# Will this change to a Trainium2 kernel pass its check?

The kernel runs 3 model parts in a row (internvit, dcn, santa) on the 8 cores of one Trainium2 chip. It is written with Tile and Bass and kept as a source tree under src/, which a build step joins into one file. The check builds it, runs it in the instruction-level simulator with the race detector on, and compares the outputs with a reference. The source before the change passes.

## The change

~~~diff
--- a/src/internvit/ln1.py
+++ b/src/internvit/ln1.py
@@ -2,6 +2,7 @@
 from src.internvit import config as cfg
 from src.common.types import ACT, ALU, LOG_EXP, P
 DVE_COPIES = (3, 6)
+EARLY = 4
 def statistics(k, v):
     nc, ins, c = k.nc, k.ins, k.c
     with k.flows.section("vit_statistics") as f:
@@ -12,6 +13,9 @@
         f.finish(e, v.pk0, v.vrow)
         for b, n in enumerate("qkv"):
             f.finish(f.load(f.sp, k.sems.w[b], v.wraw[:, b], ins[cfg.N + "w_" + n].rearrange("(k p) c -> p k c", p=P)), v.wraw)
+        v.loaded = [x_load(k, f, v, b) for b in range(EARLY)]
+        for b in range(EARLY):
+            f.finish(v.loaded[b], v.xs)
         for i in range(2):
             own = f.load(f.sp, k.sems.own[1], v.xo[64 * i : 64 * i + 64, :], ins[cfg.N + "x"][bass.ds(k.spid * cfg.OWN + cfg.HALF * i, cfg.OWN), :])
         f.finish(own, v.xo)
@@ -36,11 +40,13 @@
     p = f.dve.tick(nc.vector.memset(v.ka[64:128, :, :], 0.0))
     f.dve.wait(p)
     f.finish(f.dve.tick(nc.vector.memset(v.ka[64:65, :, :], 1.0)), v.ka)
+def x_load(k, f, v, b):
+    return f.load(f.sp, k.sems.x[b], v.xs[:, b, :], k.ins[cfg.N + "x"][b * P : (b + 1) * P, :])
 def xs_loads(k, f, v):
     f.dve.tick(k.nc.vector.tensor_copy(v.mrs[:], v.mrall[:]))
     there = (f.dve.sem, f.dve.n, f.dve.section)
     f.sp.wait(there)
-    v.loaded = [f.load(f.sp, k.sems.x[b], v.xs[:, b, :], k.ins[cfg.N + "x"][b * P : (b + 1) * P, :]) for b in range(8)]
+    v.loaded += [x_load(k, f, v, b) for b in range(EARLY, 8)]
     f.dve.wait(there)
 class Norm1:
     def __init__(self, k, f, v, banks):
--- a/src/internvit/mlp.py
+++ b/src/internvit/mlp.py
@@ -1,13 +1,14 @@
 from src.internvit import config as cfg
 from src.internvit.feed import Up, down
 from src.internvit.norm2 import Half
+from src.common.pe import warm
 from src.common.types import ALU, GELU, wide
 def first(k, v, m):
     nc, pp = k.nc, k.arena.pp
     with k.flows.section("vit_mlp_a") as f:
         b = Half(k, f, v, m, "B", pp[3][:, 1, 0:128], f.pool)
         o = b.project(pp[3][:, 0, :].rearrange("p (k q) -> p k q", k=8))
-        k.stream.issue(f, "sd2", o)
+        k.stream.issue(f, "sd1", o)
         f.finish(o, v.gotB, k.stream.slot("wo0"), k.stream.slot("wo1"))
         b.residual()
         up = Up(k, f, m, "A")
@@ -42,13 +43,14 @@
         f.pool.wait(up.done[3])
         f.finish(f.pool.tick(k.nc.gpsimd.memset(flag[:], 1.0)), flag)
         d = down(k, f, m, pp[3], up.out, range(8))
+        warm(k, pp[2][:, 0, :], 20)
+        f.end(pp[2], k.c.ones, lanes=("pe",))
         f.finish(d, m.hid, pp[3], *(k.stream.slot(f"down{j}") for j in range(2)))
         f.finish(up.done[3], m.hB, *(k.stream.slot(f"up{j}") for j in range(4)))
         f.finish(up.out[3], k.late.cols, pp[0], pp[1])
 def second_down(k, m):
     with k.flows.section("vit_down_b") as f:
         done = down(k, f, m, k.arena.pp[3], None, range(8, 16))
-        k.stream.issue(f, "sd3", done)
         share(k, f, m, "B", k.arena.pp[3], done, None, 2)
 def share(k, f, m, h, pair, done, carried, first):
     nc = k.nc
--- a/src/santa/down.py
+++ b/src/santa/down.py
@@ -8,6 +8,7 @@
         f.pe.wait(free.get(n - 4))
         for j in range(8):
             f.pe.wait(hid[j])
+            k.stream.ready(f.pe, f"sd{j // 2}")
             ins = nc.tensor.matmul(bank, w[j // 2][:, j % 2, m * P : (m + 1) * P], s.hid[:, j, :], start=j == 0, stop=j == 7)
         z = f.pe.tick(ins)
         part = (s.part0, s.part1)[i]
@@ -18,20 +19,17 @@
         if core >= 6:
             f.finish(free[n], part)
     return z, (free[14], free[15])
-def reduce(k, s, d):
-    nc, pp = k.nc, k.arena.pp
-    with k.flows.section("santa_reduce") as f:
+def reduce(k, s, d, i):
+    nc, pp, got = k.nc, k.arena.pp, (s.got0, s.got1)[i]
+    with k.flows.section(f"santa_reduce{i}") as f:
         for b, (n, y2) in enumerate(((128, s.y2a), (64, s.y2b))):
-            t, bank = slice(b * P, b * P + n), pp[b]
-            for i, got in enumerate((s.got0, s.got1)):
-                o = bank[:n, i, 0:P]
-                for r in range(8):
-                    nc.tensor.matmul(o, got[:, r, t], k.c.ident[:], start=r == 0, stop=False)
-                ins = nc.tensor.matmul(o, d.y1T[:, i, t], k.c.ident[:], start=False, stop=True)
-            z = f.pe.tick(ins)
+            t, o = slice(b * P, b * P + n), pp[i][:n, b, 0:P]
+            for r in range(8):
+                nc.tensor.matmul(o, got[:, r, t], k.c.ident[:], start=r == 0, stop=False)
+            z = f.pe.tick(nc.tensor.matmul(o, d.y1T[:, i, t], k.c.ident[:], start=False, stop=True))
             f.dve.wait(z)
-            m = f.dve.tick(nc.vector.tensor_add(y2[:n, :].rearrange("p (i c) -> p i c", i=2), bank[:n, :, 0:P], s.bd[:n, :].rearrange("p (i c) -> p i c", i=2)))
-            f.finish(m, y2, bank)
-        f.finish(m, s.bd)
-        f.finish(z, s.got0, s.got1, d.y1T, k.c.ident)
+            m = f.dve.tick(nc.vector.tensor_add(y2[:n, i, :], o, s.bd[:n, i * P : (i + 1) * P]))
+            f.finish(m, y2)
+        f.finish(m, s.bd, pp[i])
+        f.finish(z, got, d.y1T, k.c.ident)
 
--- a/src/santa/mlp.py
+++ b/src/santa/mlp.py
@@ -6,11 +6,12 @@
     with k.flows.section("santa_mlp") as f:
         rows = spread(k, f, s, pp[2])
         warm(k, pp[3][:, 1, :], 16)
-        norm = Norm(k, f, s, rows)
+        norm = Norm(k, f, s, rows, pp[2])
         hid = up(k, f, s, norm, [pp[i // 2][:, i % 2, :].rearrange("p (m q) -> p m q", m=2) for i in range(4)])
-        f.sp.wait(norm.h[3])
+        k.stream.issue(f, "sd3", norm.h[1])
+        f.pe.wait(norm.last)
         z, last = down(k, f, s, hid, [pp[2 + i // 2][:, i % 2, :] for i in range(4)])
-        f.finish(hid[-1], pp[0], pp[1], s.tt, s.mr, s.mv, s.rs, s.yall, s.st3all, k.tail.cols, k.c.eps5, k.c.ones)
+        f.finish(hid[-1], pp[0], pp[1], s.tt, s.mv, s.rs, s.yall, s.st3all, k.tail.cols, k.c.eps5, k.c.ones)
         f.finish(last[0], pp[2], pp[3])
         f.finish(last[1], pp[2], pp[3])
         f.finish(z, s.hid, s.h, k.c.identf, *(k.stream.slot(f"s{n}{j}") for n in "ud" for j in range(4)))
--- a/src/santa/plan.py
+++ b/src/santa/plan.py
@@ -2,8 +2,8 @@
 PLACES = {
     "part0": ([8, 192], BF16, 51200),
     "part1": ([8, 192], BF16, 54272),
-    "y2a": ([256], BF16, 57344),
-    "y2b": ([256], BF16, 57856),
+    "y2a": ([2, 128], BF16, 57344),
+    "y2b": ([2, 128], BF16, 57856),
     "bd": ([256], BF16, 72640),
 }
 OVER_UP = {
@@ -13,7 +13,6 @@
     "st3all": ([8, 3, 6], F32, 12288),
     "tt": ([4, 192], F32, 16384),
     "h": ([16, 192], BF16, 19456),
-    "mr": ([2, 192], F32, 25600),
     "hid": ([8, 192], BF16, 27136),
     "mv": ([3, 2], F32, 30208),
     "rs": ([3], F32, 30240),
@@ -21,5 +20,5 @@
 ROWS_Y0A = {"y0a": ([4, 1024], BF16, 0)}
 ROWS_Y0B = {"every0": ([8, 512], BF16, 0)}
 ROWS_Y1 = {"every1": ([8, 4, 256], BF16, 0)}
-ROWS_Y2 = {"every2": ([8, 256], BF16, 0), "every3": ([8, 256], BF16, 4096)}
+ROWS_Y2 = {f"every2{h}{i}": ([8, 128], BF16, 2048 * (2 * i + "ab".index(h))) for i in range(2) for h in "ab"}
 
--- a/src/santa/up.py
+++ b/src/santa/up.py
@@ -15,19 +15,17 @@
         for b in range(3):
             col = s.mv[:, b, 0:1] if i == 0 else s.rs[:, b : b + 1]
             ins = nc.tensor.matmul(bank[:, i, 64 * b : 64 * b + 64], col.broadcast_to([P, P]), c.identf[:, 1::2], start=b == 0, stop=b == 2, skip_group_check=True)
-    m = f.pe.tick(ins)
-    f.dve.wait(m)
-    return f.dve.tick(nc.vector.tensor_copy(s.mr[:], bank[:, :, 0:192]))
+    return f.pe.tick(ins)
 class Norm:
-    def __init__(self, k, f, s, spread):
-        self.k, self.f, self.s, self.spread, self.h = k, f, s, spread, {}
+    def __init__(self, k, f, s, spread, rows):
+        self.k, self.f, self.s, self.spread, self.rows, self.h = k, f, s, spread, rows, {}
     def block(self, j):
         k, f, s, nc = self.k, self.f, self.s, self.k.nc
         t = s.tt[:, j % 4, :]
         f.dve.wait(self.spread, self.h.get(j - 4))
-        m = f.dve.tick(nc.vector.tensor_tensor(t, s.yall[:, j // 2, j % 2, :], s.mr[:, 0, :], ALU.subtract))
+        m = f.dve.tick(nc.vector.tensor_tensor(t, s.yall[:, j // 2, j % 2, :], self.rows[:, 0, 0:192], ALU.subtract))
         f.dve.wait(m)
-        m = f.dve.tick(nc.vector.tensor_tensor(t, t, s.mr[:, 1, :], ALU.mult))
+        m = self.last = f.dve.tick(nc.vector.tensor_tensor(t, t, self.rows[:, 1, 0:192], ALU.mult))
         f.act.wait(m)
         self.h[j] = f.act.tick(nc.scalar.activation(s.h[:, j, :], t, ACT.Identity, bias=k.tail.col(cfg.N + "b_m", j), scale=k.tail.col(cfg.N + "g_m", j)))
 def up(k, f, s, norm, banks):
--- a/src/schedule.py
+++ b/src/schedule.py
@@ -31,7 +31,7 @@
     k.tail = Pack(k, dcn.COLUMNS + santa.COLUMNS, d.pk2, d.cols2)
     k.pid, k.spid = k.nc.vector.partition_id(), k.nc.sync.partition_id()
     return v, m, d, s
-def store(k, s, i):
+def store(k, s, i, part=0):
     o = k.outs[i]
     rows = lambda out, in_: k.nc.sync.dma_start(out=out, in_=in_, cond=k.spid == 0)
     if i == 0:
@@ -42,10 +42,10 @@
         for b in range(4):
             rows(o.rearrange("(b p) (r c) -> b p r c", p=P, r=8)[b], s.every1[:, :, b, :])
     else:
-        rows(o[0:P, :].rearrange("p (r c) -> p r c", r=8), s.every2[:])
-        rows(o[P:192, :].rearrange("p (r c) -> p r c", r=8), s.every3[0:64])
+        for h, a, n in (("a", 0, P), ("b", P, 64)):
+            rows(o[a : a + n, :].rearrange("p (r m c) -> m p r c", r=8, m=2)[part], getattr(s, f"every2{h}{part}")[0:n])
 def arrivals(v, m, d, s):
-    return [v.mrall, v.gotA, v.gotB, *(getattr(m, n + h) for n in "hg" for h in "AB"), d.yT, d.flags, d.x1allA, d.d2gotA, d.x1allB, d.d2gotB, d.stallA, d.stallB, d.h2allA, d.h2allB, s.st3all, s.yall, s.every0, s.every1, s.got0, s.got1, s.every2, s.every3]
+    return [v.mrall, v.gotA, v.gotB, *(getattr(m, n + h) for n in "hg" for h in "AB"), d.yT, d.flags, d.x1allA, d.d2gotA, d.x1allB, d.d2gotB, d.stallA, d.stallB, d.h2allA, d.h2allB, s.st3all, s.yall, s.every0, s.every1, s.got0, s.got1, *(getattr(s, f"every2{h}{i}") for i in range(2) for h in "ab")]
 def pair(line, out, mine):
     line.landed(line.to_sibling(out, mine), out)
 def run(k):
@@ -73,12 +73,12 @@
             line.landed(line.swap(getattr(d, "d2got" + h)[:], getattr(d, "d2p" + h)[:], "R p s c -> s p R c"), getattr(d, "d2got" + h)[:])
         vmlp.second_down(k, m)
         pair(line, m.gB[:], m.sB[:])
-        vmlp.total(k, m, "B")
         cross1.run(k, d)
         for h in "AB":
             for n, pattern in (("stall", "R p b c -> S p R b c"), ("h2all", "R p c -> S p R c")):
                 t, src = getattr(d, n + h), getattr(d, n[:2] + h)
                 line.landed(line.gather(t[:], src[:], pattern), t[:])
+        vmlp.total(k, m, "B")
         finish.run(k, d, m, s)
         line.landed(line.gather(s.st3all[:], d.st3[:], "R p b c -> S p R b c"), s.st3all[:])
         line.landed(line.gather(s.yall[:], d.y1T[:], "R p m t -> S p R m t"), s.yall[:])
@@ -87,10 +87,12 @@
         smlp.run(k, s)
         store(k, s, 0)
         store(k, s, 1)
-        line.landed(line.swap(s.got0[:], s.part0[:], "R p s t -> s p R t"), s.got0[:])
-        line.landed(line.swap(s.got1[:], s.part1[:], "R p s t -> s p R t"), s.got1[:])
-        reduce(k, s, d)
-        line.to_first(lambda r: s.every2[:, r], s.y2a[:], s.every2)
-        line.to_first(lambda r: s.every3[0:64, r], s.y2b[0:64], s.every3)
-        store(k, s, 2)
+        for i, (got, part) in enumerate(((s.got0, s.part0), (s.got1, s.part1))):
+            line.landed(line.swap(got[:], part[:], "R p s t -> s p R t"), got[:])
+            reduce(k, s, d, i)
+            for h, n, y2 in (("a", P, s.y2a), ("b", 64, s.y2b)):
+                every = getattr(s, f"every2{h}{i}")
+                line.to_first(lambda r: every[0:n, r], y2[0:n, i], every)
+        for i in range(2):
+            store(k, s, 2, i)
 
~~~

## Review

The diff ends the stream issue of mlp.first at sd1 instead of sd2, moves the issue up to sd3 into src/santa/mlp.py, and adds a ready wait in src/santa/down.py. Where is the stream defined, and where does every issue, ready and slot of it stand in src/?

~~~text
$ grep -rnE 'stream|"sd|sd\{' src
src/internvit/norm2.py:15:        w = [k.stream.view("wo0"), k.stream.view("wo1")]
src/internvit/feed.py:10:        w = [k.stream.view(f"up{g // 2 * 2 + i}") for i in range(2)]
src/internvit/feed.py:26:        w = k.stream.view(f"down{j // 4}")
src/internvit/mlp.py:10:        k.stream.issue(f, "sd2", o)
src/internvit/mlp.py:11:        f.finish(o, v.gotB, k.stream.slot("wo0"), k.stream.slot("wo1"))
src/internvit/mlp.py:26:        f.finish(up.done[3], m.hA, *(k.stream.slot(f"up{j}") for j in range(4)))
src/internvit/mlp.py:45:        f.finish(d, m.hid, pp[3], *(k.stream.slot(f"down{j}") for j in range(2)))
src/internvit/mlp.py:46:        f.finish(up.done[3], m.hB, *(k.stream.slot(f"up{j}") for j in range(4)))
src/internvit/mlp.py:51:        k.stream.issue(f, "sd3", done)
src/internvit/mlp.py:64:    f.finish(done, m.hid, *(k.stream.slot(f"down{j}") for j in range(first, 4)))
src/internvit/half_b.py:38:        f.finish(o, k.stream.slot("wo0"), k.stream.slot("wo1"))
src/internvit/enter.py:11:        k.stream.issue(f, "su0")
src/schedule.py:21:    k.stream.plan(vit.loads(ins) + dcn.loads(ins) + santa.loads(ins), [*range(19), 0, 1, 6])
src/dcn/cross0.py:22:        m = product(k, f, self.z[0], k.stream.view("c0"), self.rhs, 8)
src/dcn/cross0.py:33:        m = product(k, f, self.z[1], k.stream.view("d1"), self.rhs, 8)
src/dcn/cross0.py:40:        w = k.stream.view("d23", 0)
src/dcn/cross0.py:75:        f.finish(b.hidden, d.yT, k.stream.slot("c0"), k.stream.slot("d1"))
src/dcn/cross0.py:76:        f.finish(b.shared, k.stream.slot("d23"), k.c.ident)
src/dcn/finish.py:35:        w3 = k.stream.view("d23", 1)
src/dcn/finish.py:62:        f.finish(z, d.h2allA, d.h2allB, k.stream.slot("d23"))
src/dcn/weights.py:6:        w = k.stream.view(key)
src/dcn/weights.py:7:        k.stream.ready(f.dve, key)
src/dcn/weights.py:9:        f.finish(m, k.stream.slot(key))
src/dcn/cross1.py:11:            z = product(k, f, z1, k.stream.view("c1"), lambda j: x1all[:, j // 2, j % 2, :], 16)
src/dcn/cross1.py:43:        f.finish(z, k.stream.slot("c1"))
src/common/kernel.py:5:from src.common.stream import Stream
src/common/kernel.py:13:        self.stream = Stream(self.tc, self.arena)
src/santa/down.py:4:    w = [k.stream.view(f"sd{j}") for j in range(4)]
src/santa/config.py:8:    return out + [(f"sd{j}", [(rows("w_down")[:, 2 * j : 2 * j + 2, :], (2, 2048))]) for j in range(4)]
src/santa/mlp.py:16:        f.finish(z, s.hid, s.h, k.c.identf, *(k.stream.slot(f"s{n}{j}") for n in "ud" for j in range(4)))
src/santa/up.py:35:    w = [k.stream.view(f"su{j}") for j in range(4)]
~~~

The grep printed each stream use: the plan at src/schedule.py:21 has places range(19), 0, 1, 6, and issue calls stand in enter.py:11 and mlp.py:10 and 51. Next is src/common/stream.py, for what issue, ready and plan do: which loads does an issue launch, and which wait does it place?

~~~text
$ cat -n src/common/stream.py | sed -n '1,60p'
1	class Stream:
2	    def __init__(self, tc, arena):
3	        self.arena = arena
4	        self.sems = [tc.alloc_semaphore(f"slot_{i}") for i in range(len(arena.ring))]
5	        self.keys, self.loads, self.slots, self.marks = [], {}, {}, {}
6	        self.next = 0
7	    def plan(self, loads, slots):
8	        for (key, parts), slot in zip(loads, slots, strict=True):
9	            self.keys.append(key)
10	            self.loads[key], self.slots[key] = parts, slot
11	    def slot(self, key):
12	        return self.arena.ring[self.slots[key]]
13	    def view(self, key, part=0):
14	        at = 0
15	        for i, (_, (a, b)) in enumerate(self.loads[key]):
16	            if i == part:
17	                return self.slot(key)[:, at : at + a * b].rearrange("p (a b) -> p a b", a=a)
18	            at += a * b
19	    def issue(self, flow, upto, credit=None):
20	        flow.sp.wait(credit)
21	        last = self.keys.index(upto)
22	        while self.next <= last:
23	            key = self.keys[self.next]
24	            for part, (src, _) in enumerate(self.loads[key]):
25	                self.marks[key] = flow.load(flow.sp, self.sems[self.slots[key]], self.view(key, part), src)
26	            flow.finish(self.marks[key], self.slot(key))
27	            self.next += 1
28	    def ready(self, lane, key):
29	        lane.wait(self.marks[key])
~~~

The file shows that issue loads each key not yet issued, up to the named one, on the sp lane, calls finish on its slot and stores a mark, and ready passes that mark to the lane's wait. Next are the plan at src/schedule.py:21 and the run order after it: in which order do the loads lists and sections stand?

~~~text
$ cat -n src/schedule.py | sed -n '1,80p'
1	from types import SimpleNamespace
2	from src.common import consts
3	from src.common.params import Pack
4	from src.common.types import BF16, P
5	from src.dcn import config as dcn
6	from src.dcn import cross0, cross1, finish, weights
7	from src.dcn import plan as dplan
8	from src.internvit import config as vit
9	from src.internvit import enter, half_b, ln1
10	from src.internvit import mlp as vmlp
11	from src.internvit import plan as vplan
12	from src.internvit.attend import Attend
13	from src.santa import config as santa
14	from src.santa import mlp as smlp
15	from src.santa import plan as splan
16	from src.santa.down import reduce
17	def setup(k):
18	    sem, ins = k.tc.alloc_semaphore, k.ins
19	    k.sems = SimpleNamespace(x=[sem(f"x{i}") for i in range(8)], own=[sem(f"own{i}") for i in range(2)], w=[sem(f"w{i}") for i in range(3)], early=sem("early"), late=sem("late"), tail=sem("tail"))
20	    consts.make(k)
21	    k.stream.plan(vit.loads(ins) + dcn.loads(ins) + santa.loads(ins), [*range(19), 0, 1, 6])
22	    place, over = k.arena.place, k.arena.over_slots
23	    v, m, d, s = place("vit", vplan.ENTER), place("mlp", vplan.MLP), place("dcn", dplan.PLACES), place("santa", splan.PLACES)
24	    more = [(d, place("dcn2", dplan.LATER)), (d, over("dcn3", dplan.OVER_UP, 2, 4)), (d, over("dcn4", dplan.OVER_C0, 10))]
25	    more += [(s, over("santa2", splan.OVER_UP, 2, 4)), (s, over("rows0", splan.ROWS_Y0A, 11)), (s, over("rows1", splan.ROWS_Y0B, 7))]
26	    more += [(s, over("rows2", splan.ROWS_Y1, 8, 2)), (s, over("rows3", splan.ROWS_Y2, 10))]
27	    for layer, tensors in more:
28	        vars(layer).update(vars(tensors))
29	    k.early = Pack(k, vit.EARLY, v.pk0, v.cols0, v.cols0b)
30	    k.late = Pack(k, vit.LATE, v.pk1, v.cols1, v.cols1b)
31	    k.tail = Pack(k, dcn.COLUMNS + santa.COLUMNS, d.pk2, d.cols2)
32	    k.pid, k.spid = k.nc.vector.partition_id(), k.nc.sync.partition_id()
33	    return v, m, d, s
34	def store(k, s, i):
35	    o = k.outs[i]
36	    rows = lambda out, in_: k.nc.sync.dma_start(out=out, in_=in_, cond=k.spid == 0)
37	    if i == 0:
38	        rows(o[0:512, :].rearrange("(b p) c -> p b c", p=P), s.y0a[:])
39	        for h in range(2):
40	            rows(o[512:1024, 512 * h : 512 * h + 512].rearrange("(r q) c -> q r c", r=8), s.every0[64 * h : 64 * h + 64])
41	    elif i == 1:
42	        for b in range(4):
43	            rows(o.rearrange("(b p) (r c) -> b p r c", p=P, r=8)[b], s.every1[:, :, b, :])
44	    else:
45	        rows(o[0:P, :].rearrange("p (r c) -> p r c", r=8), s.every2[:])
46	        rows(o[P:192, :].rearrange("p (r c) -> p r c", r=8), s.every3[0:64])
47	def arrivals(v, m, d, s):
48	    return [v.mrall, v.gotA, v.gotB, *(getattr(m, n + h) for n in "hg" for h in "AB"), d.yT, d.flags, d.x1allA, d.d2gotA, d.x1allB, d.d2gotB, d.stallA, d.stallB, d.h2allA, d.h2allB, s.st3all, s.yall, s.every0, s.every1, s.got0, s.got1, s.every2, s.every3]
49	def pair(line, out, mine):
50	    line.landed(line.to_sibling(out, mine), out)
51	def run(k):
52	    v, m, d, s = setup(k)
53	    pp, tiles = k.arena.pp, arrivals(v, m, d, s)
54	    att = Attend(k, v, (pp[0], pp[3]), [pp[2][:, i, :] for i in range(2)], [pp[1][:, i, :] for i in range(2)])
55	    with k.x.line(len(tiles), [t[tuple(slice(None) for _ in t.shape)] for t in tiles]) as line:
56	        ln1.statistics(k, v)
57	        line.landed(line.gather(v.mrall[:], v.mr[:], "R p c -> S p R c"), v.mrall[:])
58	        enter.run(k, v, att)
59	        line.landed(enter.to_owners(line, v.mixa, v.gotA), v.gotA[:])
60	        half_b.run(k, v, m, att)
61	        line.landed(enter.to_owners(line, v.mixb, v.gotB), v.gotB[:])
62	        pair(line, m.hA[:, 1], m.hA[:, 0])
63	        vmlp.first(k, v, m)
64	        pair(line, m.hB[:, 1], m.hB[:, 0])
65	        pair(line, m.gA[:], m.sA[:])
66	        vmlp.total(k, m, "A")
67	        line.landed(line.gather(d.yT[:], m.y0A[:], "R p k j -> S p R k j"), d.yT[:])
68	        vmlp.second_up(k, m, lambda f: weights.load_rows(k, f, d, (s.bd, santa.N + "b_down")), lambda f: weights.fold(k, f), d.flag)
69	        line.meet(d.flags, d.flag)
70	        cross0.run(k, d)
71	        for h in "AB":
72	            line.landed(line.gather(getattr(d, "x1all" + h)[:], getattr(d, "x1h" + h)[:], "R p m c -> S p R m c"), getattr(d, "x1all" + h)[:])
73	            line.landed(line.swap(getattr(d, "d2got" + h)[:], getattr(d, "d2p" + h)[:], "R p s c -> s p R c"), getattr(d, "d2got" + h)[:])
74	        vmlp.second_down(k, m)
75	        pair(line, m.gB[:], m.sB[:])
76	        vmlp.total(k, m, "B")
77	        cross1.run(k, d)
78	        for h in "AB":
79	            for n, pattern in (("stall", "R p b c -> S p R b c"), ("h2all", "R p c -> S p R c")):
80	                t, src = getattr(d, n + h), getattr(d, n[:2] + h)
~~~

The stream file shows that keys are taken in the order of the loads lists and that issue calls flow.load, flow.finish and the wait of the sp lane. Where are the flow class, the ring, the loads lists and their keys defined in src/?

~~~text
$ grep -rnE '^class |def loads|ring|out \+|return \[\(|PLACES|OVER_|ROWS_' src
src/internvit/config.py:13:def loads(ins):
src/internvit/config.py:16:    out += [(f"up{j}", [(rows("w_up")[:, 4 * (j % 2) : 4 * (j % 2) + 4, D * (j // 2) : D * (j // 2) + D], (4, D))]) for j in range(4)]
src/internvit/config.py:17:    out += [(f"down{j}", [(rows("w_down")[:, 4 * j : 4 * j + 4, :], (4, D))]) for j in range(4)]
src/internvit/norm2.py:4:class Half:
src/internvit/feed.py:3:class Up:
src/internvit/attend.py:6:class Attend:
src/internvit/qkv.py:3:class Project:
src/internvit/ln1.py:45:class Norm1:
src/schedule.py:23:    v, m, d, s = place("vit", vplan.ENTER), place("mlp", vplan.MLP), place("dcn", dplan.PLACES), place("santa", splan.PLACES)
src/schedule.py:24:    more = [(d, place("dcn2", dplan.LATER)), (d, over("dcn3", dplan.OVER_UP, 2, 4)), (d, over("dcn4", dplan.OVER_C0, 10))]
src/schedule.py:25:    more += [(s, over("santa2", splan.OVER_UP, 2, 4)), (s, over("rows0", splan.ROWS_Y0A, 11)), (s, over("rows1", splan.ROWS_Y0B, 7))]
src/schedule.py:26:    more += [(s, over("rows2", splan.ROWS_Y1, 8, 2)), (s, over("rows3", splan.ROWS_Y2, 10))]
src/dcn/config.py:5:def loads(ins):
src/dcn/config.py:8:    return out + [("d23", [(rows("w_d2"), (2, 1024)), (rows("w_d3"), (8, 256))])]
src/dcn/cross0.py:12:class HalfCross:
src/dcn/plan.py:2:PLACES = {
src/dcn/plan.py:32:OVER_UP = {
src/dcn/plan.py:40:OVER_C0 = {
src/common/params.py:2:class Pack:
src/common/arena.py:13:class Arena:
src/common/arena.py:20:        self.ring = [self._at(f"ring{i}", [SLOT_BYTES // 2], BF16, RING_AT + i * SLOT_BYTES) for i in range(SLOTS)]
src/common/arena.py:21:        self.ring += [self._at(f"ring{SLOTS + i}", [SLOT_BYTES // 2], BF16, WORK_AT + LATE_AT + i * SLOT_BYTES) for i in range(LATE_SLOTS)]
src/common/flow.py:4:class Lane:
src/common/flow.py:16:class Flow:
src/common/flow.py:31:class Flows:
src/common/stream.py:1:class Stream:
src/common/stream.py:4:        self.sems = [tc.alloc_semaphore(f"slot_{i}") for i in range(len(arena.ring))]
src/common/stream.py:12:        return self.arena.ring[self.slots[key]]
src/common/consts.py:3:PLACES = {
src/common/consts.py:12:    c, nc = k.arena.place("const", PLACES, CONST_AT, CONST_BYTES), k.nc
src/common/exchange.py:5:class Line:
src/common/exchange.py:40:class Exchange:
src/common/kernel.py:6:class Kernel:
src/santa/config.py:5:def loads(ins):
src/santa/config.py:8:    return out + [(f"sd{j}", [(rows("w_down")[:, 2 * j : 2 * j + 2, :], (2, 2048))]) for j in range(4)]
src/santa/plan.py:2:PLACES = {
src/santa/plan.py:9:OVER_UP = {
src/santa/plan.py:21:ROWS_Y0A = {"y0a": ([4, 1024], BF16, 0)}
src/santa/plan.py:22:ROWS_Y0B = {"every0": ([8, 512], BF16, 0)}
src/santa/plan.py:23:ROWS_Y1 = {"every1": ([8, 4, 256], BF16, 0)}
(45 lines in all)
~~~

The run order shows vmlp.total B and the sections, and the ring lists stand in src/common/arena.py:20-21, with late slots in the work area. The sections use the wait, finish and end of src/common/flow.py: how do they turn into instructions?

~~~text
$ cat -n src/common/flow.py | sed -n '1,75p'
1	from contextlib import contextmanager
2	ENGINES = ("pe", "act", "dve", "pool", "sp")
3	SETS = 3
4	class Lane:
5	    def __init__(self, eng, sem, section):
6	        self.eng, self.sem, self.section, self.n, self.seen = eng, sem, section, 0, {}
7	    def tick(self, ins):
8	        ins.then_inc(self.sem, 1)
9	        self.n += 1
10	        return (self.sem, self.n, self.section)
11	    def wait(self, *marks):
12	        for mark in marks:
13	            if mark is not None and mark[2] == self.section and self.seen.get(id(mark[0]), 0) < mark[1]:
14	                self.seen[id(mark[0])] = mark[1]
15	                self.eng.wait_ge(mark[0], mark[1])
16	class Flow:
17	    def __init__(self, done, lanes, section):
18	        self.done, self.lanes, self.section, self.loads = done, lanes, section, {}
19	        for name, lane in lanes.items():
20	            setattr(self, name, lane)
21	    def load(self, lane, sem, out, in_):
22	        lane.eng.dma_start(out=out, in_=in_).then_inc(sem, 16)
23	        self.loads[sem] = self.loads.get(sem, 0) + 16
24	        return (sem, self.loads[sem], self.section)
25	    def finish(self, mark, *tensors):
26	        self.done.setdefault(mark[:2], []).extend(t[:] for t in tensors)
27	    def end(self, *tensors, lanes=ENGINES):
28	        for name in lanes:
29	            if self.lanes[name].n:
30	                self.finish((self.lanes[name].sem, self.lanes[name].n), *tensors)
31	class Flows:
32	    def __init__(self, tc):
33	        nc = tc.nc
34	        self.tc, self.count = tc, 0
35	        self.engines = dict(pe=nc.tensor, act=nc.scalar, dve=nc.vector, pool=nc.gpsimd, sp=nc.sync)
36	        self.sems = [{e: tc.alloc_semaphore(f"{e}{i}") for e in ENGINES} for i in range(SETS)]
37	    @contextmanager
38	    def section(self, name):
39	        sems = self.sems[self.count % SETS]
40	        self.count += 1
41	        done = {}
42	        flow = Flow(done, {e: Lane(self.engines[e], sems[e], self.count) for e in ENGINES}, self.count)
43	        with self.tc.tile_critical(name=name, done=done):
44	            yield flow
45	            for lane in flow.lanes.values():
46	                if lane.n:
47	                    done.setdefault((lane.sem, lane.n), [])
48	            for sem, n in flow.loads.items():
49	                done.setdefault((sem, n), [])
~~~

The earlier grep pointed to src/common/arena.py:20-21 for the ring slots. At which byte offsets of the arena do slots, late slots and overlays lie?

~~~text
$ cat -n src/common/arena.py | sed -n '1,60p'
1	from types import SimpleNamespace
2	from concourse import mybir
3	from src.common.types import BF16, F32, P
4	SLOTS, SLOT_BYTES = 15, 8192
5	CONST_BYTES = 1536
6	LATE_SLOTS, LATE_AT = 4, 8192
7	RING_AT = 0
8	CONST_AT = RING_AT + SLOTS * SLOT_BYTES
9	WORK_AT = CONST_AT + CONST_BYTES
10	WORK_BYTES = 86 * 1024
11	TOTAL = WORK_AT + WORK_BYTES
12	SIZE = {F32: 4, BF16: 2}
13	class Arena:
14	    def __init__(self, nc, stack):
15	        self.nc = nc
16	        base = -(-nc.sbuf_base // 32) * 32
17	        stack.enter_context(nc.sbuf_tensor("arena", [P, TOTAL + 32], mybir.dt.uint8))
18	        assert base + TOTAL <= nc.sbuf_usable_end
19	        self.base = base
20	        self.ring = [self._at(f"ring{i}", [SLOT_BYTES // 2], BF16, RING_AT + i * SLOT_BYTES) for i in range(SLOTS)]
21	        self.ring += [self._at(f"ring{SLOTS + i}", [SLOT_BYTES // 2], BF16, WORK_AT + LATE_AT + i * SLOT_BYTES) for i in range(LATE_SLOTS)]
22	        self.pp = [nc.alloc_psum_tensor(f"pp{i}", [P, 2, 512], F32) for i in range(4)]
23	    def over_slots(self, layer, places, slot, n=1):
24	        return self.place(layer, places, RING_AT + slot * SLOT_BYTES, n * SLOT_BYTES)
25	    def _at(self, name, free, dtype, offset):
26	        return self.nc.alloc_sbuf_tensor_at(name, [P, *free], dtype, offset=self.base + offset)
27	    def place(self, layer, places, area=WORK_AT, limit=WORK_BYTES):
28	        out = SimpleNamespace()
29	        for name, (free, dtype, offset) in places.items():
30	            size = SIZE[dtype]
31	            for n in free:
32	                size *= n
33	            assert offset % 32 == 0 and offset + size <= limit, (layer, name, offset, size)
34	            setattr(out, name, self._at(f"{layer}_{name}", free, dtype, area + offset))
35	        return out
~~~

The diff starts the first four x loads in the statistics section of src/internvit/ln1.py instead of in xs_loads. In that file, what did the loads wait for before, and which semaphores and tiles do both sections use?

~~~text
$ cat -n src/internvit/ln1.py | sed -n '1,80p'
1	import concourse.bass as bass
2	from src.internvit import config as cfg
3	from src.common.types import ACT, ALU, LOG_EXP, P
4	DVE_COPIES = (3, 6)
5	def statistics(k, v):
6	    nc, ins, c = k.nc, k.ins, k.c
7	    with k.flows.section("vit_statistics") as f:
8	        xl = f.load(f.sp, k.sems.own[0], v.xl[:], ins[cfg.N + "x"][bass.ds(k.spid * P, P), :])
9	        nc.scalar.preload_act_table_set(LOG_EXP)
10	        k.early.load(f, f.act, k.sems.early)
11	        e = f.load(f.act, k.sems.early, v.vrow[0:1, :], ins[cfg.N + "b_v"].rearrange("(o c) -> o c", o=1))
12	        f.finish(e, v.pk0, v.vrow)
13	        for b, n in enumerate("qkv"):
14	            f.finish(f.load(f.sp, k.sems.w[b], v.wraw[:, b], ins[cfg.N + "w_" + n].rearrange("(k p) c -> p k c", p=P)), v.wraw)
15	        for i in range(2):
16	            own = f.load(f.sp, k.sems.own[1], v.xo[64 * i : 64 * i + 64, :], ins[cfg.N + "x"][bass.ds(k.spid * cfg.OWN + cfg.HALF * i, cfg.OWN), :])
17	        f.finish(own, v.xo)
18	        f.finish(k.late.load(f, f.act, k.sems.late), v.pk1)
19	        f.dve.wait(xl)
20	        for i in range(2):
21	            m = f.dve.tick(nc.vector.bn_stats(v.st6[:, i, :], v.xl[:, 512 * i : 512 * i + 512]))
22	        f.dve.wait(m)
23	        m = f.dve.tick(nc.vector.bn_aggr(v.mr[:], v.st6[:]))
24	        f.act.wait(m)
25	        m = f.act.tick(nc.scalar.activation(v.mr[:, 1:2], v.mr[:, 1:2], ACT.Ln, bias=c.eps6[:]))
26	        f.act.wait(m)
27	        m = f.act.tick(nc.scalar.activation(v.mr[:, 1:2], v.mr[:, 1:2], ACT.Exp, scale=-0.5))
28	        f.finish(m, v.mr, v.xl, v.st6, c.eps6)
29	        fixed_parts(k, f, v)
30	def fixed_parts(k, f, v):
31	    nc = k.nc
32	    nc.gpsimd.memset(v.va[:, 0, :, 64:128], 1.0)
33	    f.finish(f.pool.tick(nc.gpsimd.memset(v.va[:, 1, :, 0:64], 1.0)), v.va)
34	    nc.vector.memset(v.mneg[:], 0.0)
35	    f.finish(f.dve.tick(nc.vector.memset(v.qa[64:128, :, :], 0.0)), v.qa, v.mneg)
36	    p = f.dve.tick(nc.vector.memset(v.ka[64:128, :, :], 0.0))
37	    f.dve.wait(p)
38	    f.finish(f.dve.tick(nc.vector.memset(v.ka[64:65, :, :], 1.0)), v.ka)
39	def xs_loads(k, f, v):
40	    f.dve.tick(k.nc.vector.tensor_copy(v.mrs[:], v.mrall[:]))
41	    there = (f.dve.sem, f.dve.n, f.dve.section)
42	    f.sp.wait(there)
43	    v.loaded = [f.load(f.sp, k.sems.x[b], v.xs[:, b, :], k.ins[cfg.N + "x"][b * P : (b + 1) * P, :]) for b in range(8)]
44	    f.dve.wait(there)
45	class Norm1:
46	    def __init__(self, k, f, v, banks):
47	        self.k, self.f, self.v, self.banks = k, f, v, banks
48	        self.scaled, self.turned, self.out = {}, {}, {}
49	    def scale(self, b):
50	        f, v, nc = self.f, self.v, self.k.nc
51	        f.dve.wait(v.loaded[b], self.turned.get(b - 3))
52	        self.scaled[b] = f.dve.tick(nc.vector.tensor_scalar(v.xn[:, b % 3, :], v.xs[:, b, :], v.mrs[:, b, 0:1], v.mrs[:, b, 1:2], ALU.subtract, ALU.mult))
53	    def turn(self, b):
54	        f, v, nc, k = self.f, self.v, self.k.nc, self.k
55	        n = len(self.banks)
56	        bank = self.banks[b % n]
57	        f.pe.wait(self.scaled[b], self.out.get(b - n))
58	        for j in range(cfg.KB):
59	            ins = nc.tensor.matmul(bank[:, j, :], v.xn[:, b % 3, j * P : (j + 1) * P], k.c.ident[:], start=True, stop=True)
60	        self.turned[b] = f.pe.tick(ins)
61	        lane, copy = (f.dve, nc.vector.tensor_copy) if b in DVE_COPIES else (f.act, nc.scalar.copy)
62	        lane.wait(self.turned[b])
63	        self.out[b] = lane.tick(copy(v.xnT[:, :, b * P : (b + 1) * P], bank))
~~~

The read lines show Lane.wait skips a mark from another section (flow.py:13), so the four early x loads depend on the done map. Next are the placements, warm, tile_critical and uses of xs in src/: where do xs and mrall lie?

~~~text
$ grep -rnE 'BF16, [0-9]+\)|F32, [0-9]+\)|def warm|warm\(|tile_critical|\.xs\b' src
src/internvit/half_b.py:35:        warm(k, pp[3][:, 0, :], 24)
src/internvit/plan.py:3:    "xs": ([8, 1024], BF16, 0),
src/internvit/plan.py:4:    "xn": ([3, 1024], BF16, 16384),
src/internvit/plan.py:5:    "xnT": ([8, 1024], BF16, 22528),
src/internvit/plan.py:6:    "xl": ([1024], BF16, 16384),
src/internvit/plan.py:7:    "pT": ([4, 512], BF16, 81920),
src/internvit/plan.py:8:    "rc": ([512], F32, 86016),
src/internvit/plan.py:9:    "wraw": ([3, 8, 128], BF16, 79872),
src/internvit/plan.py:10:    "ws": ([3, 8, 128], BF16, 45056),
src/internvit/plan.py:11:    "qa": ([2, 1024], BF16, 51200),
src/internvit/plan.py:12:    "ka": ([2, 1024], BF16, 55296),
src/internvit/plan.py:13:    "va": ([2, 8, 128], BF16, 59392),
src/internvit/plan.py:14:    "mixa": ([512], BF16, 63488),
src/internvit/plan.py:15:    "mixb": ([512], BF16, 64512),
src/internvit/plan.py:16:    "gotA": ([8, 64], BF16, 65536),
src/internvit/plan.py:17:    "gotB": ([8, 64], BF16, 66560),
src/internvit/plan.py:18:    "xo": ([1024], BF16, 67584),
src/internvit/plan.py:19:    "xb": ([8, 128], F32, 69632),
src/internvit/plan.py:20:    "pk0": ([128], BF16, 73728),
src/internvit/plan.py:21:    "pk1": ([128], BF16, 73984),
src/internvit/plan.py:22:    "cols0": ([18], F32, 74496),
src/internvit/plan.py:23:    "cols0b": ([18], BF16, 74592),
src/internvit/plan.py:24:    "cols1": ([64], F32, 74656),
src/internvit/plan.py:25:    "cols1b": ([64], BF16, 74912),
src/internvit/plan.py:26:    "vrow": ([128], BF16, 75168),
src/internvit/plan.py:27:    "cqk": ([2], F32, 75424),
src/internvit/plan.py:28:    "cqs": ([1], F32, 75456),
src/internvit/plan.py:29:    "cv": ([128], F32, 75488),
src/internvit/plan.py:30:    "st6": ([2, 6], F32, 76000),
src/internvit/plan.py:31:    "mr": ([2], F32, 76064),
src/internvit/plan.py:32:    "mrall": ([8, 2], F32, 76096),
src/internvit/plan.py:33:    "mrs": ([8, 2], F32, 76224),
src/internvit/plan.py:34:    "mneg": ([2, 4, 72], BF16, 76512),
src/internvit/plan.py:37:    "hA": ([2, 8, 64], BF16, 79872),
src/internvit/plan.py:38:    "xhA": ([8, 64], BF16, 81920),
src/internvit/plan.py:39:    "xhB": ([8, 64], BF16, 82944),
src/internvit/plan.py:40:    "sqA": ([8, 64], BF16, 83968),
src/internvit/plan.py:41:    "sqB": ([8, 64], BF16, 84992),
src/internvit/plan.py:42:    "rsA": ([64], F32, 86016),
src/internvit/plan.py:43:    "rsB": ([64], F32, 86272),
(129 lines in all)
~~~

The plan lines place xs at 0 to 16384 in the work area, apart from xl at 16384 and wraw at 79872, while warm was printed for half_b.py:35. In src/internvit/mlp.py, who uses pp[2] in second_up, and what do total and share of half B touch now that total is run after cross1?

~~~text
$ cat -n src/internvit/mlp.py | sed -n '18,90p'
18	        b.variance()
19	        b.finish()
20	        b.carry()
21	        nc.scalar.preload_act_table_set(GELU)
22	        for g in range(4):
23	            if g > 1:
24	                up.part(g)
25	            up.gelu(g)
26	        f.finish(up.done[3], m.hA, *(k.stream.slot(f"up{j}") for j in range(4)))
27	        f.finish(b.rsm, pp[3], k.c.eps6)
28	        f.finish(b.sqm, m.xhB)
29	        f.finish(b.varied, m.xhB, m.sqB, m.rsB, k.c.ones)
30	        f.finish(b.carried, m.rsB, m.cB, m.x2B, v.xb, m.db)
31	        f.finish(up.out[3], pp[0], pp[1])
32	        share(k, f, m, "A", pp[2], down(k, f, m, pp[2], up.out), b.carried, 0)
33	def second_up(k, m, beside, fold, flag):
34	    pp = k.arena.pp
35	    with k.flows.section("vit_up_b") as f:
36	        beside(f)
37	        up = Up(k, f, m, "B")
38	        for g in range(4):
39	            up.part(g)
40	            up.gelu(g)
41	        fold(f)
42	        f.pool.wait(up.done[3])
43	        f.finish(f.pool.tick(k.nc.gpsimd.memset(flag[:], 1.0)), flag)
44	        d = down(k, f, m, pp[3], up.out, range(8))
45	        f.finish(d, m.hid, pp[3], *(k.stream.slot(f"down{j}") for j in range(2)))
46	        f.finish(up.done[3], m.hB, *(k.stream.slot(f"up{j}") for j in range(4)))
47	        f.finish(up.out[3], k.late.cols, pp[0], pp[1])
48	def second_down(k, m):
49	    with k.flows.section("vit_down_b") as f:
50	        done = down(k, f, m, k.arena.pp[3], None, range(8, 16))
51	        k.stream.issue(f, "sd3", done)
52	        share(k, f, m, "B", k.arena.pp[3], done, None, 2)
53	def share(k, f, m, h, pair, done, carried, first):
54	    nc = k.nc
55	    out = pair[:].rearrange("p b (m q) -> p (b m) q", m=4)
56	    ls = wide(k.late.block(cfg.N + "ls_m", cfg.KB), cfg.OWN)
57	    c, x2, s = (getattr(m, n + h) for n in ("c", "x2", "s"))
58	    f.dve.wait(done, carried)
59	    f.finish(f.dve.tick(nc.vector.tensor_mul(s[:], out[:, :, 64:128], ls)), s)
60	    t = f.dve.tick(nc.vector.tensor_mul(c[:], out[:, :, 0:64], ls))
61	    f.dve.wait(t)
62	    o = f.dve.tick(nc.vector.tensor_add(c[:], c[:], x2[:]))
63	    f.finish(o, c, x2, pair, k.late.cols)
64	    f.finish(done, m.hid, *(k.stream.slot(f"down{j}") for j in range(first, 4)))
65	def total(k, m, h):
66	    with k.flows.section("vit_total_" + h) as f:
67	        c, g, y = (getattr(m, n + h) for n in ("c", "g", "y0"))
68	        f.finish(f.pool.tick(k.nc.gpsimd.tensor_tensor(y[:], c[:], g[:], ALU.add)), c, g, y)
~~~

The flow lines hand done to tile_critical (flow.py:43), and slot semaphore slot_1 is now counted inside the santa section. Where in the library does the handling of done stand?

~~~text
$ grep -rnE 'tile_critical|done\b.*sem|sem_clear|clear_sem|critical.*(clear|reset|done)' lib/concourse
(library or docs, not printed)
~~~

The diff puts warm on pp[2] before f.end in second_up, and the mlp lines show pp[2] used by the A half at mlp.py:32; total B touches cB, gB and y0B. The library grep pointed to lib/concourse/tile_rust.pyi:849. How does done, as described there, treat semaphores used again by later sections, such as slot_1 and the lane sets?

~~~text
$ cat -n lib/concourse/tile_rust.pyi | sed -n '847,926p'
(library or docs, not printed)
~~~

Still open are the body of warm, the placements of the B half, stall, h2all and slot 10 tiles, and the down loop. Next are the placements and these bodies in src/: where do the bytes of total B lie?

~~~text
$ grep -rnE '"[cgs]B": |"y0B": |"(stall|h2all|st|h2|x1all|d2got|x1h|d2p)[AB]?.*": \(|"[dx]1?.*": \(\[.*BF16, [0-9]{4,5}|_d2|def (warm|down|to_first|landed|swap|spread)|pe\.tick|P, n|tick\(ins\)|every|"got[01]' src
src/main.py:18:    spec.update(dcn_g_n=VEC, dcn_b_n=VEC, dcn_w_d2=(ALL8, None))
src/internvit/norm2.py:19:        self.projected, self.bank = f.pe.tick(ins), bank
src/internvit/feed.py:15:        self.done[g] = f.pe.tick(ins)
src/internvit/feed.py:21:        self.out[g] = f.act.tick(ins)
src/internvit/feed.py:22:def down(k, f, m, pair, hid, blocks=range(16)):
src/internvit/feed.py:31:    return f.pe.tick(ins)
src/internvit/half_b.py:10:    t = f.pe.tick(ins)
src/internvit/plan.py:4:    "xn": ([3, 1024], BF16, 16384),
src/internvit/plan.py:5:    "xnT": ([8, 1024], BF16, 22528),
src/internvit/plan.py:6:    "xl": ([1024], BF16, 16384),
src/internvit/plan.py:18:    "xo": ([1024], BF16, 67584),
src/internvit/plan.py:30:    "st6": ([2, 6], F32, 76000),
src/internvit/plan.py:38:    "xhA": ([8, 64], BF16, 81920),
src/internvit/plan.py:39:    "xhB": ([8, 64], BF16, 82944),
src/internvit/plan.py:47:    "cB": ([8, 64], F32, 47104),
src/internvit/plan.py:49:    "sB": ([8, 64], BF16, 50176),
src/internvit/plan.py:52:    "y0B": ([8, 64], BF16, 60416),
src/internvit/plan.py:58:    "gB": ([8, 64], BF16, 78848),
src/internvit/attend.py:21:        m = f.pe.tick(ins)
src/internvit/attend.py:35:        m = self.rowed = f.pe.tick(ins)
src/internvit/attend.py:45:        m = f.pe.tick(nc.tensor.matmul(bank, v.ka[:, h, kb * P : (kb + 1) * P], v.qa[:, h, half * cfg.HALF : (half + 1) * cfg.HALF], start=True, stop=True))
src/internvit/attend.py:54:        self.read[n] = f.pe.tick(nc.tensor.matmul(self.mixbanks[s % 2], v.va[:, h, kb, :], v.pT[:, n % RING, :], start=kb == 0, stop=kb == 7))
src/internvit/qkv.py:13:            self.scaled.append(lane.tick(ins))
src/internvit/qkv.py:23:        m = self.constant = f.pe.tick(nc.tensor.matmul(o, c.ones[0:1, :], v.vrow[0:1, :], start=False, stop=True))
src/internvit/qkv.py:35:        return f.pe.tick(ins)
src/internvit/qkv.py:36:    def spread(self, i, half, bank, m):
src/internvit/qkv.py:53:        m = f.pe.tick(ins)
src/internvit/qkv.py:59:            self.done["v", half] = (f.dve.tick(ins),)
src/internvit/ln1.py:60:        self.turned[b] = f.pe.tick(ins)
src/schedule.py:40:            rows(o[512:1024, 512 * h : 512 * h + 512].rearrange("(r q) c -> q r c", r=8), s.every0[64 * h : 64 * h + 64])
src/schedule.py:43:            rows(o.rearrange("(b p) (r c) -> b p r c", p=P, r=8)[b], s.every1[:, :, b, :])
src/schedule.py:45:        rows(o[0:P, :].rearrange("p (r c) -> p r c", r=8), s.every2[:])
src/schedule.py:46:        rows(o[P:192, :].rearrange("p (r c) -> p r c", r=8), s.every3[0:64])
src/schedule.py:48:    return [v.mrall, v.gotA, v.gotB, *(getattr(m, n + h) for n in "hg" for h in "AB"), d.yT, d.flags, d.x1allA, d.d2gotA, d.x1allB, d.d2gotB, d.stallA, d.stallB, d.h2allA, d.h2allB, s.st3all, s.yall, s.every0, s.every1, s.got0, s.got1, s.every2, s.every3]
src/schedule.py:85:        line.to_first(lambda r: s.every0[:, r], m.y0r[:], s.every0)
src/schedule.py:86:        line.to_first(lambda r: s.every1[:, r], d.y1[:], s.every1)
src/schedule.py:93:        line.to_first(lambda r: s.every2[:, r], s.y2a[:], s.every2)
src/schedule.py:94:        line.to_first(lambda r: s.every3[0:64, r], s.y2b[0:64], s.every3)
src/dcn/config.py:4:COLUMNS = [N + n for n in ("b_c0", "b_c1", "b_d1", "b_d2")]
src/dcn/config.py:8:    return out + [("d23", [(rows("w_d2"), (2, 1024)), (rows("w_d3"), (8, 256))])]
(91 lines in all)
~~~

The stub shows only that done maps a semaphore and count to tensors, not how counts are reused, and the last grep gave sB, cB, y0B and gB but neither warm nor the dcn tiles. No fault was found on the lines read.

## Verdict

1. x loads: four move to vit_statistics. xs lies at 0 to 16384, apart from xl, xn, wraw and xo (plan.py:3-18). Lane.wait skips marks of another section (flow.py:13), so scale's waits for these vanish; the finish of all four marks on xs guards them through Tile.
2. Stream: sd2 and sd3 are now issued in santa_mlp. The credit is norm.h[1], and issue finishes each slot (stream.py:26). The new ready for sd{j // 2} matches two blocks per key (santa/config.py:8); it acts for sd2 and sd3, while sd0 and sd1 rest on Tile. How done treats slot_1 and slot_6 was not read: open, weighed low.
3. pp[2]: the norm now reads the rows from PSUM, where before it read their copy in s.mr. PE waits for norm.last before down reuses the banks; up uses pp[0] and pp[1].
4. The split reduce gives each i its own pp[i]; b takes separate halves of it, and done names got, y2 and pp[i].
5. every2 tiles of 2048 bytes at 0, 2048, 4096 and 6144 fill the 8192 bytes of slot 10 exactly. Readiness in exchange.py was not read: open.
6. total B touches cB, gB and y0B (mlp.py:67-68); it moves after the gathers, and the dcn offsets were not read: open. The body of warm is open too.
7. The heaviest risk is an unread overlap or semaphore reset; it likely comes out clean.

Forecast: passes.

## The check

~~~text
tile_stack_internvit_dcn_santa.py: 34 modules, 1390 lines
Relative error of output 0 in the simulator: 2.823e-03
Relative error of output 1 in the simulator: 4.592e-03
Relative error of output 2 in the simulator: 5.191e-03
1 passed
~~~

## What the pass rests on

The check passed, with relative errors up to 5.191e-03. The diff adds a ready wait in santa/down.py, and the loads of sd2 and sd3 now run in the same section. In that file, which line is that wait, and what else orders the PE reads of these slots?

~~~text
$ cat -n src/santa/down.py | sed -n '1,22p'
1	from src.common.types import P
2	def down(k, f, s, hid, banks):
3	    nc, free, marks = k.nc, {}, {}
4	    w = [k.stream.view(f"sd{j}") for j in range(4)]
5	    for n in range(16):
6	        i, core = n // 8, n % 8
7	        m, bank = 2 * core + i, banks[n % 4][:, 0:192]
8	        f.pe.wait(free.get(n - 4))
9	        for j in range(8):
10	            f.pe.wait(hid[j])
11	            k.stream.ready(f.pe, f"sd{j // 2}")
12	            ins = nc.tensor.matmul(bank, w[j // 2][:, j % 2, m * P : (m + 1) * P], s.hid[:, j, :], start=j == 0, stop=j == 7)
13	        z = f.pe.tick(ins)
14	        part = (s.part0, s.part1)[i]
15	        lane = (f.dve, f.act)[n % 2]
16	        lane.wait(z)
17	        copy = nc.vector.tensor_copy if n % 2 == 0 else nc.scalar.copy
18	        free[n] = lane.tick(copy(part[:, core, :], bank))
19	        if core >= 6:
20	            f.finish(free[n], part)
21	    return z, (free[14], free[15])
22	def reduce(k, s, d, i):
~~~

The read shows that src/santa/down.py:11 is the wait of PE for the weight keys, while lines 8 and 10 wait for bank copies and hid marks. Without line 11, does the race detector see the loads of sd2 and sd3 against the matmuls of line 12?

The change issues sd2 and sd3 inside santa_mlp, where Tile orders nothing between the engines of one section. Line 11 of src/santa/down.py makes PE wait for the marks of slot_1 and slot_6 before it reads w[2] and w[3]. The waits on hid and free follow ACT and DVE work, and the credit norm.h[1] only starts the loads. Without line 11 the DMA writes into ring slots 1 and 6 are unordered with the matmul reads, so the race detector should report a data race on these slots.

~~~diff
--- a/src/santa/down.py
+++ b/src/santa/down.py
@@ -8,7 +8,6 @@
         f.pe.wait(free.get(n - 4))
         for j in range(8):
             f.pe.wait(hid[j])
-            k.stream.ready(f.pe, f"sd{j // 2}")
             ins = nc.tensor.matmul(bank, w[j // 2][:, j % 2, m * P : (m + 1) * P], s.hid[:, j, :], start=j == 0, stop=j == 7)
         z = f.pe.tick(ins)
         part = (s.part0, s.part1)[i]
~~~

The run should fail with a RaceCondition between a DMA write to ring slot 1 or 6 on the sp queue and a PE matmul read in santa_mlp; a conflicting-read message is the likely alternative.

~~~text
tile_stack_internvit_dcn_santa.py: 34 modules, 1389 lines
E   concourse.bass_interp.WorkerRaceCondition: Worker process crashed during simulation: 1 (exit code 1), 2 (exit code 1), 3 (exit code 1), 4 (exit code 1), 5 (exit code 1), 6 (exit code 1), 7 (exit code 1), 8 (exit code 1)
E   Worker 1 raised bass_rust.RaceCondition: Single-core race (core 0)
E   READ(timed_kernel/ring1_95) without proper synchronization with prior op WRITE(timed_kernel/ring1_95) that updates slot_1 to 32, but this READ only waited on slot_1 >= 16. The prior op is SDMA packets on HWDGE queue of SP (qSPDynamicHW) engines 0,1,2,3,4,5,6,7,8,9,10,11,12,13,14,15 (#48 on engine 0).
E   Prior Instruction I-3441 :  SP DMACopy wait:S[collective_2_88]>=16 out=[dt.bfloat16@timed_kernel/ring1_95_set:[[4096, 128], [2048, 2], [1, 2048]]] in=[dt.bfloat16@santa_w_down_set+1048576:[[2048, 128], [262144, 2], [1, 2048]]] queue=qSPDynamicHW mode=Copy oob_is_err=True cce_op=AluOpType.bypass single_packet=False ant_dge_precooked=True  update:S[slot_1]+=16 layer=timed_kernel
E   Current Instruction I-3453 :  PE Matmult wait:S[act0]>=47 out=[dt.float32@pp2_set:[[1024, 128], [1, 192]]] in=[dt.bfloat16@timed_kernel/santa2_hid_239_set+768:[[1536, 128], [1, 192]], dt.bfloat16@timed_kernel/ring1_95_set:[[4096, 128], [1, 128]]] start_tensor_calc=False stop_tensor_calc=False tile_size=(128, 128) tile_position=(0, 0)  layer=timed_kernel
E   Prior WRITE AP: PhysicalAccessPattern(ap=[[4096, 128], [2048, 2], [1, 2048]], offset=0, dtype=dt.bfloat16, dynamic_ap_info=None, memref='timed_kernel/ring1_95', memsetref='timed_kernel/ring1_95_set', shape_register=None, bass_ap=None)
E   Current READ AP: PhysicalAccessPattern(ap=[[4096, 128], [1, 128]], offset=0, dtype=dt.bfloat16, dynamic_ap_info=None, memref='timed_kernel/ring1_95', memsetref='timed_kernel/ring1_95_set', shape_register=None, bass_ap=None)
E   Shadow view of prior WRITE:1594
E   Shadow view of current READ:532
E   Prior Instruction Traceback:
E     File "test_sim_stack_internvit_dcn_santa.py", line 1161, in test_tile_stack_internvit_dcn_santa
E       _rtest()
E     File "test_sim_stack_internvit_dcn_santa.py", line 867, in test_tile_stack_internvit_dcn_santa
E       _ret = tile_stack_internvit_dcn_santa_kernel(tc, ins, outs)
E     File "src/main.py:23, in tile_stack_internvit_dcn_santa_kernel
E       schedule__run(k)
E     File "src/schedule.py:87, in schedule__run
E       santa_mlp__run(k, s)
E     File "src/santa/mlp.py:11, in santa_mlp__run
E       k.stream.issue(f, "sd3", norm.h[1])
E     File "src/common/stream.py:25, in issue
E       self.marks[key] = flow.load(flow.sp, self.sems[self.slots[key]], self.view(key, part), src)
E     File "src/common/flow.py:22, in load
E       lane.eng.dma_start(out=out, in_=in_).then_inc(sem, 16)
E   Current Instruction Traceback:
E     File "test_sim_stack_internvit_dcn_santa.py", line 1161, in test_tile_stack_internvit_dcn_santa
E       _rtest()
E     File "test_sim_stack_internvit_dcn_santa.py", line 867, in test_tile_stack_internvit_dcn_santa
E       _ret = tile_stack_internvit_dcn_santa_kernel(tc, ins, outs)
E     File "src/main.py:23, in tile_stack_internvit_dcn_santa_kernel
E       schedule__run(k)
E     File "src/schedule.py:87, in schedule__run
E       santa_mlp__run(k, s)
E     File "src/santa/mlp.py:13, in santa_mlp__run
E       z, last = santa_down__down(k, f, s, hid, [pp[2 + i // 2][:, i % 2, :] for i in range(4)])
E     File "src/santa/down.py:11, in santa_down__down
E       ins = nc.tensor.matmul(bank, w[j // 2][:, j % 2, m * common_types__P : (m + 1) * common_types__P], s.hid[:, j, :], start=j == 0, stop=j == 7)
E   caused by RuntimeError: in instruction I-3453: OpDebugInfo(OpDebugInfoData { op_name: None, tensorizer_id: None, filename: Some("tile_stack_internvit_dcn_santa.py"), lineno: Some(343), bass_funcname: Some("santa_down__down"), kernel_name: Some("test_tile_stack_internvit_dcn_santa:timed_kernel"), 
E   (The other workers' errors are in this exception's `raised`, and on stderr.)
1 failed
~~~

## Why

The change issues sd2 and sd3 inside santa_mlp, into ring slots 1 and 6, and line 11 of src/santa/down.py makes PE wait for their marks before the matmuls that read them. The changed kernel passed. With that line taken away, the run failed with RaceCondition: the PE read of ring1 had waited only for slot_1 >= 16, while the sd2 load on the SP queue raises slot_1 to 32. The printed report covers ring1; the runs do not isolate slot 6, the early x loads, the moved total B or the split reduce. In these runs, once santa_mlp itself issued the loads of sd2 and sd3, the down matmuls on them passed with a wait for the marks and failed without it.

Read before the verdict: src/common/stream.py:1-60, src/schedule.py:1-80, src/common/flow.py:1-75, src/common/arena.py:1-60, src/internvit/ln1.py:1-80, src/internvit/mlp.py:18-90, lib/concourse/tile_rust.pyi:847-926.
